# Will this change to a Trainium2 kernel pass its check?

The kernel runs 3 model parts in a row (gptneo, difft, gpt2xl) on the 8 cores of one Trainium2 chip. It is written with Tile and Bass and kept as a source tree under src/, which a build step joins into one file. The check builds it, runs it in the instruction-level simulator with the race detector on, and compares the outputs with a reference. The source before the change passes.

## The change

~~~diff
--- a/src/common/chunks.py
+++ b/src/common/chunks.py
@@ -1,4 +1,5 @@
-PARTS = {2048: ((12, 0), (4, 1536)), 1536: ((12, 0),), 1600: ((16, 0),)}
+PARTS = {2048: ((12, 0), (4, 1536)), 1536: ((12, 0),)}
+RUNS = 1600
 def pieces(width, chunks):
     out, at = [], 0
     for n, first in PARTS[width]:
@@ -8,17 +9,16 @@
         at += n
     return out
 def columns(rows, width, chunks):
-    p = width // sum(n for n, _ in PARTS[width])
     for lo, hi, at, n, first in pieces(width, chunks):
-        yield lo, hi, rows[:, first : first + n * p].rearrange("t (p c) -> t c p", c=n)[:, lo - at : hi - at, :]
+        yield lo, hi, rows[:, first : first + n * 128].rearrange("t (p c) -> t c p", c=n)[:, lo - at : hi - at, :]
 def chunk(rows, width, c):
+    if width == RUNS:
+        return rows[:, c * 128 : c * 128 + 128]
     return next(columns(rows, width, range(c, c + 1)))[2][:, 0, :]
 def matrix(dst, src, width):
-    p = width // sum(n for n, _ in PARTS[width])
     return [
-        (dst[:, lo:hi, :], src[first : first + n * p, :].rearrange("(p c) n -> p c n", c=n)) for lo, hi, _, n, first in pieces(width, range(0, 99))
+        (dst[:, lo:hi, :], src[first : first + n * 128, :].rearrange("(p c) n -> p c n", c=n)) for lo, hi, _, n, first in pieces(width, range(0, 99))
     ]
 def vector(dst, src, width):
-    p = width // sum(n for n, _ in PARTS[width])
-    return [(dst[:, lo:hi], src[first : first + n * p].rearrange("(p c) -> p c", c=n)) for lo, hi, _, n, first in pieces(width, range(0, 99))]
+    return [(dst[:, lo:hi], src[first : first + n * 128].rearrange("(p c) -> p c", c=n)) for lo, hi, _, n, first in pieces(width, range(0, 99))]
 
--- a/src/common/consts.py
+++ b/src/common/consts.py
@@ -36,6 +36,7 @@
     k.act.wait_ge(k.s.cst_v, 1)
 def build(k):
     m, s, dve, pool = k.m, k.s, k.dve, k.pool
+    pool.memset(m.vrow3[:], 0.0)
     landed(pool, k, J["cst"])
     for out, col, n in ((m.cb, 0, COLS), (m.ident, IDENT, 128), (m.hsel, HSEL, 2), (m.half, HALF, 2)):
         last = pool.tensor_copy(out=out[:], in_=m.cst[:, col : col + n])
@@ -50,23 +51,21 @@
 def vectors(k, at, n, i):
     m, dve = k.m, k.dve
     if i == 0:
-        x = [J["x_" + v] for v in ("g_a", "b_a", "b_o", "g_m", "b_m", "b_down")]
-        for j in (*(J[f"{v}{h}"] for v in ("b_o", "g_m", "b_m", "b_down") for h in range(2)), J["d_g_a"], J["d_g_m"], *x):
+        for j in (*(J[f"{v}{h}"] for v in ("b_o", "g_m", "b_m", "b_down") for h in range(2)), J["d_g_a"], J["d_g_m"]):
             landed(dve, k, j)
         dve.tensor_copy(out=m.vc1[:, 32:96], in_=m.vb1[:, 32:])
         dve.tensor_copy(out=m.vc2[:], in_=m.vb2[:])
-        dve.tensor_copy(out=m.vc3[:], in_=m.vb3[:])
         return
     rows, names, out = (
         (m.vrow1, ("b_up",), m.vc1[:, 96:]), (m.lamr, ("lam",), m.lamc[:]), (m.vrow4, ("x_b_q", "x_b_k", "x_b_v", "x_b_up"), m.vc4[:]),
-        (m.vrow5, ("x_b_last",), m.vc5[:]),
+        (m.vrow5, ("x_b_last",), m.vc5[:]), (m.vrow3, [f"x_{v}{t}" for v in ("g_a", "b_a", "b_o", "g_m", "b_m", "b_down") for t in ("", "_4")], m.vc3[:]),
     )[i - 1]
     columns(k, i, rows[:], [J[v] for v in names], out)
 def settle(k, at, n):
     landed(k.dve, k, J["x_core"])
     k.dve.tensor_copy(out=k.m.selown[:], in_=k.m.x_core[:, : k.m.selown.shape[1]]).then_inc(k.s.cst_v, 1)
     for eng in (k.pe, k.act, k.pool, k.dve):
-        eng.wait_ge(k.s.cst_v, 7)
+        eng.wait_ge(k.s.cst_v, 8)
 def columns(k, i, rows, loaded, out):
     n, width = rows.shape
     for j in loaded:
--- a/src/common/own.py
+++ b/src/common/own.py
@@ -10,7 +10,7 @@
         k.dve.wait_ge(sent, 16 * (q // 2))
     return h, sent
 def fold(k, e, rx, parts, sel, width, chunks, a, alone=False):
-    p = width // chunks
+    p = 128
     pe, s = k.pe, k.s
     pe.wait_ge(*rx)
     if e:
@@ -49,7 +49,12 @@
     dve.wait_ge(s.ex_pe, PE * e + 2)
     dve.tensor_scalar(out=m.ex_mm[:p, :n], in0=k.bank[7][:p, :n], scalar1=1.0 / width, scalar2=None, op0=ALU.mult).then_inc(s.ex_v, 1)
     dve.wait_ge(s.ex_v, DVE * e + 3)
-    dve.tensor_tensor(out=ta, in0=x, in1=m.ex_mm[:p, :n].unsqueeze(1).to_broadcast([p, chunks, n]), op=ALU.subtract).then_inc(s.ex_v, 1)
+    tail = width % 128
+    full = chunks - 1 if tail else chunks
+    last = dve.tensor_tensor(out=ta[:, :full], in0=x[:, :full], in1=m.ex_mm[:p, :n].unsqueeze(1).to_broadcast([p, full, n]), op=ALU.subtract)
+    if tail:
+        last = dve.tensor_tensor(out=ta[:tail, full], in0=x[:tail, full], in1=m.ex_mm[:tail, :n], op=ALU.subtract)
+    last.then_inc(s.ex_v, 1)
     act.wait_ge(s.ex_v, DVE * e + 4)
     act.activation(out=sq, in_=ta, func=ACT.Square).then_inc(s.ex_a, 1)
     dve.wait_ge(s.ex_a, NORM * q + 1)
--- a/src/common/rows.py
+++ b/src/common/rows.py
@@ -1,5 +1,5 @@
 from src.common import exchange
-from src.common.chunks import columns
+from src.common.chunks import RUNS, columns
 from src.common.ctx import ACT, BF16, G
 def evacuate(k, n, out, width, after=(), act=False):
     b = n % G
@@ -14,7 +14,7 @@
 def complete(eng, k, n):
     for j in (n - 1, n):
         eng.wait_ge(k.s.gfree[j % G], j // G + 1)
-def turn(k, n, yT, ready, out, after=()):
+def turn(k, n, yT, width, ready, out, after=()):
     pe, s = k.pe, k.s
     p, chunks, tok = yT.shape
     pe.wait_ge(*ready)
@@ -31,20 +31,24 @@
             eng.wait_ge(*pair)
         eng.wait_ge(s.gfull[b], n // G + 1)
         copy = eng.tensor_copy if n % 2 else eng.copy
-        src = bank[:tok, : here * p].rearrange("t (c p) -> t p c", p=p)
-        for lo, hi, dst in columns(out[:tok, :], chunks * p, range(c0, c0 + here)):
-            last = copy(out=dst.rearrange("t c p -> t p c"), in_=src[:, :, lo - c0 : hi - c0])
+        if width == RUNS:
+            n_el = min(here * p, width - c0 * p)
+            last = copy(out=out[:tok, c0 * p : c0 * p + n_el], in_=bank[:tok, :n_el])
+        else:
+            src = bank[:tok, : here * p].rearrange("t (c p) -> t p c", p=p)
+            for lo, hi, dst in columns(out[:tok, :], width, range(c0, c0 + here)):
+                last = copy(out=dst.rearrange("t c p -> t p c"), in_=src[:, :, lo - c0 : hi - c0])
         last.then_inc(s.gfree[b], 1)
         n += 1
     return n
 def prepare(k, at, n, j, yT, e):
-    n = turn(k, n, yT, (k.s.ex_v, 10 * (e + 1)), k.m.yrow[:], [(k.s.txy, exchange.READ * j)] if j else [])
+    n = turn(k, n, yT, k.rows[j].shape[2], (k.s.ex_v, 10 * (e + 1)), k.m.yrow[:], [(k.s.txy, exchange.READ * j)] if j else [])
     at["y", j] = n - 1
     return n
 def publish(k, at, n, j, yT):
-    p, chunks, tok = yT.shape
+    tok, width = yT.shape[2], k.rows[j].shape[2]
     complete(k.pool, k, at["y", j])
-    exchange.gather_rows(k, k.m.yrow[:tok, : chunks * p], k.rows[j][:, :, :], getattr(k.s, f"rx_y{j}"), k.s.txy)
+    exchange.gather_rows(k, k.m.yrow[:tok, :width], k.rows[j][:, :, :], getattr(k.s, f"rx_y{j}"), k.s.txy)
 def arrived(k, at, n, j):
     k.pool.wait_ge(getattr(k.s, f"rx_y{j}"), exchange.SENDERS)
     k.pool.nop().then_inc(getattr(k.s, f"y{j}"), 1)
--- a/src/gpt2xl/blocks.py
+++ b/src/gpt2xl/blocks.py
@@ -2,6 +2,7 @@
 from src.common.ctx import ACT, ALU, G
 from src.common.stream import landed
 from src.gpt2xl.config import A, B, B_UP, BLOCK, C, D, HP, LAST, M
+from src.gpt2xl.qkv import rows as rows_of
 from src.loads import J
 from src.order import E
 def partial(k, n, lhs, weights, x, rx):
@@ -16,7 +17,7 @@
         rows.evacuate(k, n + cb, part[:, cb * BLOCK : cb * BLOCK + BLOCK], BLOCK, after)
     n += D // BLOCK
     rows.complete(k.pool, k, n - 1)
-    exchange.scatter_rows(k, part, k.m.x_recv[:], rx, exchange.buffer(k, x)[1], A)
+    exchange.scatter_rows(k, part, k.m.x_recv[:, :D], rx, exchange.buffer(k, x)[1], A)
     return n
 def oproj(k, at, n):
     k.pe.wait_ge(k.s.xa_v, 16)
@@ -34,7 +35,7 @@
         w = 128 if c2 < M - 1 else LAST
         out = k.bank[b][:w, c2 * B : c2 * B + B].rearrange("p (r t) -> p r t", r=8)
         for c in range(C):
-            last = pe.matmul(out, m.x_up[:, c, c2 * 128 : c2 * 128 + w], m.x_h2[:, :, c, :], start=c == 0, stop=c == C - 1)
+            last = pe.matmul(out, m.x_up[: rows_of(c), c, c2 * 128 : c2 * 128 + w], m.x_h2[: rows_of(c), :, c, :], start=c == 0, stop=c == C - 1)
     last.then_inc(s.gfull[b], 1)
     dve.wait_ge(s.gfull[b], n // G + 1)
     full = M - 1
--- a/src/gpt2xl/config.py
+++ b/src/gpt2xl/config.py
@@ -1,5 +1,6 @@
 from src.common.ctx import ALL
-B, D, P, C = 48, 1600, 100, 16
+B, D, P, C = 48, 1600, 128, 13
+WIDE, HALF = C * P, D % P
 H, E, HP = 4, 64, 2
 COLS, STEP = H * E, 3 * E
 PAIRS = B // 2
@@ -9,6 +10,6 @@
 SCALE = 0.125
 BLOCK = 400
 SHARDS = {"gpt2xl_w_up": (None, ALL), "gpt2xl_b_up": (ALL,), "gpt2xl_w_down": (ALL, None)}
-G_A, B_A, B_O, G_M, B_M, B_DOWN, VECS = 0, 16, 32, 48, 64, 80, 96
+G_A, B_A, B_O, G_M, B_M, B_DOWN, VECS = 0, 13, 26, 39, 52, 65, 78
 B_QKV, B_UP, VECS4 = 0, 6, 12
 
--- a/src/gpt2xl/enter.py
+++ b/src/gpt2xl/enter.py
@@ -5,15 +5,17 @@
 from src.order import E
 def send(k, at, n):
     m, s = k.m, k.s
-    n = rows.turn(k, n, m.y1T[:, :, :16], (s.ex_v, own.DVE * (E["e0"] + 1)), m.xo)
+    n = rows.turn(k, n, m.y1T[:, :, :16], 1536, (s.ex_v, own.DVE * (E["e0"] + 1)), m.xo)
     rows.complete(k.pool, k, n - 1)
     k.pool.remote_dma_broadcast_einops(m.x3[:, :1536], m.xo[:], s.ag_x, s.txx, repeat="R p f -> S (R p) f")
     return n
 def norm(k, at, n, load):
     m, s, dve, act = k.m, k.s, k.dve, k.act
-    dve.memset(m.qd[:], 0.0).then_inc(s.q_v, 1)
+    for pad in (m.x3[:, D:], m.x3n[:, D:], m.x_recv[:, D:], m.qd[:]):
+        last = dve.memset(pad, 0.0)
+    last.then_inc(s.q_v, 1)
     dve.wait_ge(s.ag_x, exchange.SENDERS)
-    dve.tensor_copy(out=m.x3[:, 1536:], in_=m.x3[:, :64]).then_inc(s.in_v, 1)
+    dve.tensor_copy(out=m.x3[:, 1536:D], in_=m.x3[:, :64]).then_inc(s.in_v, 1)
     for j in range(4):
         if j == 3:
             dve.wait_ge(s.in_v, 1)
@@ -29,36 +31,34 @@
     act.activation(out=m.x_rs[:], in_=m.x_ln[:], func=ACT.Exp, scale=-0.5).then_inc(s.in_a, 1)
     dve.wait_ge(s.in_a, 2)
     dve.tensor_scalar(
-        out=m.x3n[:], in0=m.x3[:], scalar1=m.x_mv[:, 0:1], scalar2=m.x_rs[:, 0:1], op0=ALU.subtract, op1=ALU.mult
+        out=m.x3n[:, :D], in0=m.x3[:, :D], scalar1=m.x_mv[:, 0:1], scalar2=m.x_rs[:, 0:1], op0=ALU.subtract, op1=ALU.mult
     ).then_inc(s.in_v, 1)
 def pick(k, at, n):
     m, s, pe, dve = k.m, k.s, k.pe, k.dve
+    cols = lambda first, c: m.vc3[:, first : first + c].unsqueeze(2).to_broadcast([P, c, B])
     pe.wait_ge(s.in_v, 4)
-    for half in range(2):
-        b = (n + half) % G
-        pe.wait_ge(s.gfree[b], (n + half) // G)
-        for j in range(8):
-            c = half * 8 + j
-            last = pe.matmul(k.bank[b][:P, j * B : j * B + B], chunk(m.x3n[:], D, c), m.selx, start=True, stop=True)
+    for half, c0 in enumerate((0, 8)):
+        b, here = n % G, min(8, C - c0)
+        pe.wait_ge(s.gfree[b], n // G)
+        for j in range(here):
+            last = pe.matmul(k.bank[b][:, j * B : j * B + B], chunk(m.x3n[:], D, c0 + j), m.selx, start=True, stop=True)
         last.then_inc(s.gfull[b], 1)
-    b = (n + 2) % G
-    pe.wait_ge(s.gfree[b], (n + 2) // G)
+        dve.wait_ge(s.gfull[b], n // G + 1)
+        dve.wait_ge(s.in_v, 4 + half)
+        ps = k.bank[b][:, : here * B].rearrange("p (c t) -> p c t", c=here)
+        dve.tensor_tensor(out=m.x_ta[:, :here], in0=ps, in1=cols(G_A + c0, here), op=ALU.mult).then_inc(s.gfree[b], 1)
+        dve.wait_ge(s.gfree[b], n // G + 1)
+        dve.tensor_tensor(out=m.x_h[:, c0 : c0 + here, :], in0=m.x_ta[:, :here], in1=cols(B_A + c0, here), op=ALU.add).then_inc(s.in_v, 1)
+        n += 1
+    return n
+def own_rows(k, at, n):
+    m, s, pe, dve, b = k.m, k.s, k.pe, k.dve, n % G
+    pe.wait_ge(s.gfree[b], n // G)
     for c in range(C):
-        last = pe.matmul(k.bank[b][:P, c * A : c * A + A], chunk(m.x3[:], D, c), m.selown[:], start=True, stop=True)
+        last = pe.matmul(k.bank[b][:, c * A : c * A + A], chunk(m.x3[:], D, c), m.selown[:], start=True, stop=True)
     last.then_inc(s.gfull[b], 1)
-    cols = lambda first, n, w: m.vc3[:, first : first + n].unsqueeze(2).to_broadcast([P, n, w])
-    for half in range(2):
-        b = (n + half) % G
-        dve.wait_ge(s.gfull[b], (n + half) // G + 1)
-        dve.wait_ge(s.in_v, 4 + half)
-        ps = k.bank[b][:P, : 8 * B].rearrange("p (c t) -> p c t", c=8)
-        dve.tensor_tensor(out=m.x_ta[:P], in0=ps, in1=cols(G_A + 8 * half, 8, B), op=ALU.mult).then_inc(s.gfree[b], 1)
-        dve.wait_ge(s.gfree[b], (n + half) // G + 1)
-        dve.tensor_tensor(out=m.x_h[:, half * 8 : half * 8 + 8, :], in0=m.x_ta[:P], in1=cols(B_A + 8 * half, 8, B), op=ALU.add).then_inc(s.in_v, 1)
-    b = (n + 2) % G
-    dve.wait_ge(s.gfull[b], (n + 2) // G + 1)
-    dve.tensor_tensor(
-        out=m.x_own[:], in0=k.bank[b][:P, : C * A].rearrange("p (c t) -> p c t", c=C), in1=cols(B_O, C, A), op=ALU.add
-    ).then_inc(s.gfree[b], 1)
-    return n + 3
+    dve.wait_ge(s.gfull[b], n // G + 1)
+    bias = m.vc3[:, B_O : B_O + C].unsqueeze(2).to_broadcast([P, C, A])
+    dve.tensor_tensor(out=m.x_own[:], in0=k.bank[b][:, : C * A].rearrange("p (c t) -> p c t", c=C), in1=bias, op=ALU.add).then_inc(s.gfree[b], 1)
+    return n + 1
 
--- a/src/gpt2xl/exchange.py
+++ b/src/gpt2xl/exchange.py
@@ -1,10 +1,11 @@
 from src.common import exchange, own
 from src.common.ctx import ALU
-from src.gpt2xl.config import A, B_DOWN, B_M, C, D, G_M, P
+from src.gpt2xl.config import A, B_DOWN, B_M, C, D, G_M, HALF, P
 from src.order import E, Q
 def attn_out(k, at, n):
     m, s = k.m, k.s
     e, q, x = E["x0"], Q["x0"], m.x_own[:]
+    k.dve.memset(own.shaped(m.ex_ta, P, C, A)[HALF:, C - 1, :], 0.0)
     ps = own.fold(k, e, (s.a2a_x0, exchange.SENDERS), [m.x_recv[:]], m.sel6, D, C, A)
     own.add(k, e, x, ps, x)
     own.sums(k, e, q, x, P, C, mean=True)
--- a/src/gpt2xl/plan.py
+++ b/src/gpt2xl/plan.py
@@ -3,7 +3,7 @@
 from src.common import arena
 from src.common.ctx import BF16, F32
 from src.common.stream import Load
-from src.gpt2xl.config import A, B, C, COLS, D, E, H, HID, HP, LAST, M, P, PAIRS, STEP, VECS4
+from src.gpt2xl.config import A, B, C, COLS, D, E, H, HALF, HID, HP, LAST, M, P, PAIRS, STEP, VECS4, WIDE
 def core_table():
     t = np.zeros((8, 128, 8), np.float32)
     for r in range(8):
@@ -22,7 +22,7 @@
     at = arena.row(k, at, ("xo", [16, 1536], BF16))
     return arena.row(
         k, at,
-        ("x_ta", [128, 8, B], F32), ("x3n", [128, D], BF16), ("x_h", [P, C, B], BF16), ("x_bn", [128, 4, 6], F32), ("x_mv", [128, 2], F32),
+        ("x_ta", [128, 8, B], F32), ("x3n", [128, WIDE], BF16), ("x_h", [P, C, B], BF16), ("x_bn", [128, 4, 6], F32), ("x_mv", [128, 2], F32),
         ("x_ln", [128, 1], F32), ("x_rs", [128, 1], F32), ("x_own", [P, C, A], F32), ("x_qkv", [128, 6, B], F32),
         ("qd", [128, B, H, 2], BF16), ("kd", [128, HP, B], F32), ("x_s", [128, PAIRS * 8], F32), ("x_x", [128, H, B], BF16),
         *((f"x_{v}", [PAIRS, 2 * H], F32) for v in ("mx", "m2", "nm", "r", "t", "es", "den", "ri", "psf")), ("x_tv", [128, HP, B], F32), ("x_mix", [128, HP, B], BF16), ("x_h2", [P, 8, C, A], BF16),
@@ -32,12 +32,14 @@
     arena.row(k, first, ("ptd", [128, PAIRS, 4, 2, 2, H], BF16))
     arena.row(k, second, ("x_p", [PAIRS, 8, 2 * H, 16], BF16), ("x_psx", [PAIRS, 2 * H, E], BF16))
 def small(k):
-    i, m = k.ins, k.m
+    i, m, cleared = k.ins, k.m, [(k.s.cst_p, 1)]
     vec = lambda v: i["gpt2xl_" + v]
     own = lambda v: vec(v)[bass.ds(k.pid * STEP, COLS)].rearrange("(c p) -> c p", p=128)
     return [
         Load("x_core", m.x_core[:], k.nc.inline_tensor(core_table(), name="core_table")[bass.ds(k.pid * 128, 128), :]),
-        *(Load("x_" + v, m.vb3[:, j * C : j * C + C], vec(v).rearrange("(p c) -> p c", c=C)) for j, v in enumerate(("g_a", "b_a", "b_o", "g_m", "b_m", "b_down"))),
+        *(ld for j, v in enumerate(("g_a", "b_a", "b_o", "g_m", "b_m", "b_down")) for ld in (
+            Load("x_" + v, m.vrow3[j * C : j * C + C - 1, :], vec(v)[: D - HALF].rearrange("(c p) -> c p", p=P), cleared),
+            Load("x_" + v + "_4", m.vrow3[j * C + C - 1 : j * C + C, :HALF], vec(v)[D - HALF :].rearrange("(c p) -> c p", c=1), cleared))),
         *(Load("x_" + v, m.vrow4[2 * j : 2 * j + 2, :], own(v)) for j, v in enumerate(("b_q", "b_k", "b_v"))),
         Load("x_b_up", m.vrow4[6:VECS4, :], vec("b_up")[: HID - LAST].rearrange("(c p) -> c p", p=128)),
         Load("x_b_last", m.vrow5[:], vec("b_up")[HID - LAST :].rearrange("(c p) -> c p", c=1)),
@@ -50,13 +52,13 @@
         Load(f"{as_}{u}", dst[64 * u : 64 * u + 64], src[u][lo:hi, bass.ds(k.pid * 3, H), :, :].rearrange("j h (t r) e -> (h t) j (r e)", r=8), gate)
         for u in range(2)
     ]
-def tall(name, dst, src, gate, long=False):
-    return [Load(name, dst[:96], src[:96], gate, long), Load(name + "_4", dst[96:], src[96:], gate, long)]
-def rows(k, name):
-    return k.ins["gpt2xl_w_" + name].rearrange("(p c) n -> p c n", c=C)
+def tailed(name, dst, src, gate):
+    return [
+        Load(name, dst[:, : C - 1, :], src[: D - HALF, :].rearrange("(c p) n -> p c n", p=P), gate), Load(name + "_4", dst[:HALF, C - 1, :], src[D - HALF :, :], gate)
+    ]
 def qkv_loads(k, names, gate):
     cols = bass.ds(k.pid * STEP, COLS)
-    return [ld for n in names for ld in tall("x_w" + n, getattr(k.m, "x_w" + n)[:], rows(k, n)[:, :, cols], gate)]
+    return [ld for n in names for ld in tailed("x_w" + n, getattr(k.m, "x_w" + n)[:], k.ins["gpt2xl_w_" + n][:, cols], gate)]
 def query_loads(k, gate):
     return qkv_loads(k, "q", gate)
 def other_loads(k):
@@ -70,7 +72,7 @@
 def value_load(k, gate):
     return cache(k, "v", "x_v", (0, PAIRS), gate)
 def up_load(k):
-    return tall("x_up", k.m.x_up[:], rows(k, "up"), [(k.s.xa_pe, 1)], True)
+    return tailed("x_up", k.m.x_up[:], k.ins["gpt2xl_w_up"], [(k.s.xa_pe, 1)])
 def down_loads(k):
     gate = [(k.s.xa_pe, 4), (k.s.a2a_x0, 16)]
     down = k.ins["gpt2xl_w_down"]
--- a/src/gpt2xl/qkv.py
+++ b/src/gpt2xl/qkv.py
@@ -1,7 +1,9 @@
 from src.common.ctx import ALU, G
 from src.common.stream import landed
-from src.gpt2xl.config import B, B_QKV, C, E, HP
+from src.gpt2xl.config import B, B_QKV, C, E, HALF, HP, P
 from src.loads import J
+def rows(c):
+    return P if c < C - 1 else HALF
 def project(k, at, n):
     at["xq",] = n
     m, s, pe, dve = k.m, k.s, k.pe, k.dve
@@ -14,7 +16,7 @@
         for hp in range(HP):
             col = (part * HP + hp) * B
             for c in range(C):
-                last = pe.matmul(k.bank[b][:, col : col + B], w[:, c, hp * 128 : hp * 128 + 128], m.x_h[:, c, :], start=c == 0, stop=c == C - 1)
+                last = pe.matmul(k.bank[b][:, col : col + B], w[: rows(c), c, hp * 128 : hp * 128 + 128], m.x_h[: rows(c), c, :], start=c == 0, stop=c == C - 1)
     last.then_inc(s.gfull[b], 1)
     dve.wait_ge(s.gfull[b], n // G + 1)
     bias = m.vc4[:, B_QKV : B_QKV + 6].unsqueeze(2).to_broadcast([128, 6, B])
--- a/src/layout.py
+++ b/src/layout.py
@@ -18,7 +18,7 @@
         ("cb", [128, consts.COLS], BF16), ("ident", [128, 128], F32), ("hsel", [128, 2], F32), ("half", [128, 2], F32), ("ones", [128, 128], F32), ("eps", [128, 1], F32),
         ("vc1", [128, neo.VECS], F32), ("vc2", [128, dif.VECS], F32), ("vc3", [xl.P, xl.VECS], F32), ("vc4", [128, xl.VECS4], F32), ("vc5", [xl.LAST, 1], F32),
         ("lamc", [dif.E, 4], F32), ("lamp", [dif.E, 2], F32), ("lame", [128, 2], F32), ("cutv", [128, 2], F32),
-        ("x_core", [128, 8], F32), ("selown", [128, xl.A], BF16), ("x3", [128, xl.D], BF16),
+        ("x_core", [128, 8], F32), ("selown", [128, xl.A], BF16), ("x3", [128, xl.WIDE], BF16),
         ("ex_sq", [128, 512], F32), ("ex_ta", [128, 512], F32), ("ex_st", [128, 32], F32), ("ex_mm", [128, 32], F32),
         ("ex_ln", [128, 32], F32), ("ex_rs", [128, 32], F32), ("hown0", [128, 512], BF16), ("hown1", [128, 512], BF16),
         ("res", [128, neo.C, neo.T * neo.A], F32), ("y0T", [128, neo.C, neo.T * neo.A], BF16),
@@ -27,11 +27,11 @@
     arena.row(k, part, ("cst", [128, consts.COLS], F32))
     arena.row(
         k, recv + 16384,
-        ("vb1", [128, neo.B_UP], BF16), ("vrow1", [neo.M, 128], BF16), ("vb2", [128, dif.VECS], BF16), ("lamr", [4, dif.E], BF16), ("vb3", [xl.P, xl.VECS], BF16), ("vrow4", [xl.VECS4, 128], BF16), ("vrow5", [1, xl.LAST], BF16),
+        ("vb1", [128, neo.B_UP], BF16), ("vrow1", [neo.M, 128], BF16), ("vb2", [128, dif.VECS], BF16), ("lamr", [4, dif.E], BF16), ("vrow3", [xl.VECS, xl.P], BF16), ("vrow4", [xl.VECS4, 128], BF16), ("vrow5", [1, xl.LAST], BF16),
     )
     gather = arena.row(k, recv, ("recv", [128, 5, 2048], BF16))
     arena.row(k, recv + 1024, ("d_recv", [128, 5, dif.D], BF16))
-    arena.row(k, recv + 16384, ("x_recv", [xl.B, xl.D], BF16))
+    arena.row(k, recv + 16384, ("x_recv", [xl.B, xl.WIDE], BF16))
     front = arena.row(
         k, gather, ("hT0", [128, 8, 16, 32], BF16), ("hT1", [128, 8, 16, 32], BF16), ("hT2", [128, 8, 16, 16], BF16), ("hid0", [128, 8, 2, 128], BF16)
     )
--- a/src/loads.py
+++ b/src/loads.py
@@ -1,7 +1,7 @@
 ORDER = (
     "x0", "cst", "g_a", "b_a", "wq", "x1", "wk", "wv", "own0", "own1", "own2", "own3", "own4", "x2", "wo",
     "b_o0", "b_o1", "g_m0", "g_m1", "b_m0", "b_m1", "b_down0", "b_down1", "b_up",
-    "d_g_a", "d_g_m", "lam", "x_core", "x_g_a", "x_b_a", "x_b_o", "x_g_m", "x_b_m", "x_b_down", "x_b_q", "x_b_k", "x_b_v", "x_b_up", "x_b_last",
+    "d_g_a", "d_g_m", "lam", "x_core", *(v + t for v in ("x_g_a", "x_b_a", "x_b_o", "x_g_m", "x_b_m", "x_b_down") for t in ("", "_4")), "x_b_q", "x_b_k", "x_b_v", "x_b_up", "x_b_last",
     "x3", "x4", "up0", "up1", "dn0", "dn1",
     "cos0", "cos1", "sin0", "sin1", "g_h", "d_wq", "d_wk", "d_wv", "d_wo", "x_wq", "x_wq_4",
     "d_gate", "d_up", "d_dn",
--- a/src/schedule.py
+++ b/src/schedule.py
@@ -54,7 +54,7 @@
         ]
         steps = [s for s in steps if 0 <= s[1] < neo.T]
         if t == 2:
-            steps += [(consts.vectors, i) for i in range(5)]
+            steps += [(consts.vectors, i) for i in range(6)]
         if t == 3:
             steps.insert(2, (consts.settle,))
             steps.insert(4, (own_in.load, 0))
@@ -100,7 +100,7 @@
         (doproj.tile, 3), (dex.fold_out, 0), (xenter.send,), (load, xplan.other_keys, ("do", 3)), *((xkeys.turn, u) for u in range(6)),
     )
     return go(
-        k, at, n, up(1, 0), (dex.attn_fold, 2), (xenter.norm, True), up(1, 1), (dex.attn_norm, 2, False), (xenter.pick,), (xqkv.project,),
+        k, at, n, up(1, 0), (dex.attn_fold, 2), (xenter.norm, True), up(1, 1), (dex.attn_norm, 2, False), (xenter.pick,), (xqkv.project,), (xenter.own_rows,),
         (load, xplan.value_load, ("xq",)), *((xkeys.turn, u) for u in range(6, 12)), (own.fetch,), (xattn.scores,), (xattn.softmax,),
         (load, xplan.up_load), up(1, 2), up(1, 3), (xattn.mix,), (load, xplan.down_loads), down(1, 0), down(1, 1), down(1, 2),
         (xblocks.oproj,), *(down(1, u) for u in range(3, 6)), (xex.attn_out,), up(2, 0), (rows.arrived, 0), (dex.fold_out, 1), up(2, 1), up(2, 2),
~~~

## Review

The diff adds a pool memset of m.vrow3 in consts.build, gates twelve loads on cst_p at 1, and raises the cst_v wait in settle from 7 to 8. This read of src/common/consts.py asks where cst_p and cst_v are incremented, in what order after the memset, and how columns handles a row tile of 78 rows.

~~~text
$ cat -n src/common/consts.py | sed -n '20,92p'
20	        t[:, SUM + 128 * half : SUM + 128 * half + 128] = (i % 64 == j % 64) & (j // 64 == half)
21	        t[:, HSEL + half] = np.arange(128) // 64 == half
22	        t[:, HALF + half] = np.arange(128) % 32 // 16 == half
23	    return t
24	def loads(k):
25	    return [Load("cst", k.m.cst[:], k.nc.inline_tensor(table(), name="cst_table")[:, :])]
26	def views(k):
27	    m = k.m
28	    m.identb, m.maskd, m.maskf = (m.cb[:, c : c + 128] for c in (IDENT, MASK_D, MASK_F))
29	    m.sel16 = m.cb[:, SEL16 : SEL16 + 16]
30	    m.rot = m.cb[:96, ROT : ROT + 96]
31	    m.selx, m.sel6 = m.cb[:, SELX : SELX + 48], m.cb[:48, SEL6 : SEL6 + 6]
32	    m.sumsel = [m.cb[:, SUM + 128 * half : SUM + 128 * half + 128] for half in range(2)]
33	def fill(k):
34	    k.dve.memset(k.m.ones[:], 1.0)
35	    k.dve.memset(k.m.eps[:], EPS).then_inc(k.s.cst_v, 1)
36	    k.act.wait_ge(k.s.cst_v, 1)
37	def build(k):
38	    m, s, dve, pool = k.m, k.s, k.dve, k.pool
39	    landed(pool, k, J["cst"])
40	    for out, col, n in ((m.cb, 0, COLS), (m.ident, IDENT, 128), (m.hsel, HSEL, 2), (m.half, HALF, 2)):
41	        last = pool.tensor_copy(out=out[:], in_=m.cst[:, col : col + n])
42	    last.then_inc(s.cst_p, 1)
43	    for eng in (k.pe, k.act, dve, pool):
44	        eng.wait_ge(s.cst_p, 1)
45	    for v in ("g_a", "b_a"):
46	        landed(dve, k, J[v])
47	    dve.tensor_copy(out=m.vc1[:, :32], in_=m.vb1[:, :32]).then_inc(s.cst_v, 1)
48	    for eng in (k.act, dve):
49	        eng.wait_ge(s.cst_v, 2)
50	def vectors(k, at, n, i):
51	    m, dve = k.m, k.dve
52	    if i == 0:
53	        x = [J["x_" + v] for v in ("g_a", "b_a", "b_o", "g_m", "b_m", "b_down")]
54	        for j in (*(J[f"{v}{h}"] for v in ("b_o", "g_m", "b_m", "b_down") for h in range(2)), J["d_g_a"], J["d_g_m"], *x):
55	            landed(dve, k, j)
56	        dve.tensor_copy(out=m.vc1[:, 32:96], in_=m.vb1[:, 32:])
57	        dve.tensor_copy(out=m.vc2[:], in_=m.vb2[:])
58	        dve.tensor_copy(out=m.vc3[:], in_=m.vb3[:])
59	        return
60	    rows, names, out = (
61	        (m.vrow1, ("b_up",), m.vc1[:, 96:]), (m.lamr, ("lam",), m.lamc[:]), (m.vrow4, ("x_b_q", "x_b_k", "x_b_v", "x_b_up"), m.vc4[:]),
62	        (m.vrow5, ("x_b_last",), m.vc5[:]),
63	    )[i - 1]
64	    columns(k, i, rows[:], [J[v] for v in names], out)
65	def settle(k, at, n):
66	    landed(k.dve, k, J["x_core"])
67	    k.dve.tensor_copy(out=k.m.selown[:], in_=k.m.x_core[:, : k.m.selown.shape[1]]).then_inc(k.s.cst_v, 1)
68	    for eng in (k.pe, k.act, k.pool, k.dve):
69	        eng.wait_ge(k.s.cst_v, 7)
70	def columns(k, i, rows, loaded, out):
71	    n, width = rows.shape
72	    for j in loaded:
73	        landed(k.pe, k, j)
74	    if i > 1:
75	        k.pe.wait_ge(k.s.cst_v, 1 + i)
76	    ps = k.bank[7][:].bitcast(BF16)[:width, :n]
77	    k.pe.transpose(ps, rows, k.m.identb[:n, :n]).then_inc(k.s.cst_pe, 1)
78	    k.dve.wait_ge(k.s.cst_pe, i)
79	    k.dve.tensor_copy(out=out, in_=ps).then_inc(k.s.cst_v, 1)
~~~

build increments cst_p after the vrow3 memset on pool; columns adds one cst_v per row tile, so five give 7 and settle 8. Hazards named: six inserted names shifting queues, vrow3 or pads sharing bytes with live tiles, ex_ta zero rows. consts.py calls landed and Load; src/common/stream.py, imported by plan.py, is read to ask how queues, gates and long work.

~~~text
$ cat -n src/common/stream.py | sed -n '1,70p'
1	RING = 12
2	RUN = 1024
3	class Load:
4	    def __init__(self, name, dst, src, gate=(), long=False):
5	        self.name, self.dst, self.src, self.gate, self.long = name, dst, src, gate, long
6	def issue(k, order, loads):
7	    for ld in loads:
8	        j = order[ld.name]
9	        if j >= RING:
10	            k.sp.wait_ge(k.s.ld[j % RING], 16 * (j // RING))
11	        for sem, value in ld.gate:
12	            k.sp.wait_ge(sem, value)
13	        k.sp.dma_start(out=ld.dst, in_=ld.src, max_dma_last_dim=RUN if ld.long else None).then_inc(k.s.ld[j % RING], 16)
14	def landed(eng, k, j):
15	    eng.wait_ge(k.s.ld[j % RING], 16 * (j // RING + 1))
~~~

Stream shows one sp program order, where load j waits until load j-12 has landed and then meets its gate; long bounds the run length. The diff puts vrow3 in place of vb3 and widens x_recv and x3 in src/layout.py. This read asks where they are placed, which tiles share those bytes, and whether rows are bounded.

~~~text
$ cat -n src/layout.py | sed -n '1,75p'
1	from src.common import arena, consts, sems
2	from src.common.ctx import BF16, F32
3	from src.difft import config as dif
4	from src.difft import plan as dplan
5	from src.gpt2xl import config as xl
6	from src.gpt2xl import plan as xplan
7	from src.gptneo import config as neo
8	from src.gptneo import plan as nplan
9	def take(k):
10	    sems.take(k)
11	    place(k)
12	    arena.banks(k)
13	    consts.views(k)
14	def place(k):
15	    k.base = (k.nc.sbuf_usable_end - k.nc.sbuf_bytes_remaining + 31) // 32 * 32
16	    part = arena.row(
17	        k, 0,
18	        ("cb", [128, consts.COLS], BF16), ("ident", [128, 128], F32), ("hsel", [128, 2], F32), ("half", [128, 2], F32), ("ones", [128, 128], F32), ("eps", [128, 1], F32),
19	        ("vc1", [128, neo.VECS], F32), ("vc2", [128, dif.VECS], F32), ("vc3", [xl.P, xl.VECS], F32), ("vc4", [128, xl.VECS4], F32), ("vc5", [xl.LAST, 1], F32),
20	        ("lamc", [dif.E, 4], F32), ("lamp", [dif.E, 2], F32), ("lame", [128, 2], F32), ("cutv", [128, 2], F32),
21	        ("x_core", [128, 8], F32), ("selown", [128, xl.A], BF16), ("x3", [128, xl.D], BF16),
22	        ("ex_sq", [128, 512], F32), ("ex_ta", [128, 512], F32), ("ex_st", [128, 32], F32), ("ex_mm", [128, 32], F32),
23	        ("ex_ln", [128, 32], F32), ("ex_rs", [128, 32], F32), ("hown0", [128, 512], BF16), ("hown1", [128, 512], BF16),
24	        ("res", [128, neo.C, neo.T * neo.A], F32), ("y0T", [128, neo.C, neo.T * neo.A], BF16),
25	    )
26	    recv = arena.row(k, part, ("part0", [128, 2, 2048], BF16), ("part1", [128, 2, 2048], BF16))
27	    arena.row(k, part, ("cst", [128, consts.COLS], F32))
28	    arena.row(
29	        k, recv + 16384,
30	        ("vb1", [128, neo.B_UP], BF16), ("vrow1", [neo.M, 128], BF16), ("vb2", [128, dif.VECS], BF16), ("lamr", [4, dif.E], BF16), ("vb3", [xl.P, xl.VECS], BF16), ("vrow4", [xl.VECS4, 128], BF16), ("vrow5", [1, xl.LAST], BF16),
31	    )
32	    gather = arena.row(k, recv, ("recv", [128, 5, 2048], BF16))
33	    arena.row(k, recv + 1024, ("d_recv", [128, 5, dif.D], BF16))
34	    arena.row(k, recv + 16384, ("x_recv", [xl.B, xl.D], BF16))
35	    front = arena.row(
36	        k, gather, ("hT0", [128, 8, 16, 32], BF16), ("hT1", [128, 8, 16, 32], BF16), ("hT2", [128, 8, 16, 16], BF16), ("hid0", [128, 8, 2, 128], BF16)
37	    )
38	    arena.row(k, gather + 12288, ("xrow", [80, 2048], BF16))
39	    arena.row(k, gather + 4096, ("d_h0", [128, 8, 12, 16], BF16))
40	    xplan.weights(k, gather + 4096, gather)
41	    arena.row(k, gather + 8192, ("d_h1", [128, 8, 12, 32], BF16))
42	    arena.row(k, gather + 16384, ("d_h2", [128, 8, 12, 16], BF16))
43	    arena.row(k, front - 4096, ("d_hid", [128, 4, 2, 128], BF16))
44	    up = nplan.front(k, front)
45	    qkv = dplan.attention(k, front)
46	    out = qkv + 24576
47	    down, end = nplan.ffn(k, up, up + 32768, out)
48	    dplan.extra(k, out + 6144)
49	    ends = [dplan.gates(k, up) - down, dplan.work(k, down) - end, xplan.matrices(k, front, qkv, out) - up, xplan.work(k, down + 12800) - end]
50	    print("layout", end, k.nc.sbuf_usable_end - k.base - end, ends)
51	    assert max(ends) <= 0
~~~

Layout puts x_recv at recv+16384 and vrow3 in the row that starts there, under recv[:, 4] and beside d_recv, while xplan.weights, matrices and work start at gather, front and down+12800. Which tiles of plan.py stand where x3n is cleared early, do the 128-partition weights stay inside their ends, and which gates guard the tailed loads?

~~~text
$ cat -n src/gpt2xl/plan.py | sed -n '7,86p'
7	def core_table():
8	    t = np.zeros((8, 128, 8), np.float32)
9	    for r in range(8):
10	        for i in range(A):
11	            t[r, 2 * (A * r + i) + 1, i] = 1
12	        t[r, :, A] = r == 7
13	    return t.reshape(8 * 128, 8)
14	def matrices(k, keys, qkv, out):
15	    arena.row(k, keys, ("x_k", [128, PAIRS * 4, 128], BF16))
16	    arena.row(k, qkv, ("x_wq", [P, C, COLS], BF16), ("x_wk", [P, C, COLS], BF16), ("x_wv", [P, C, COLS], BF16))
17	    arena.row(k, qkv, ("x_v", [128, PAIRS * 4, 128], BF16))
18	    arena.row(k, keys, ("x_up", [P, C, HID], BF16))
19	    arena.row(k, qkv, ("x_dn", [128, M, D], BF16))
20	    return arena.row(k, out, ("x_wo", [128, HP, D], BF16), ("yrow", [80, 2048], BF16))
21	def work(k, at):
22	    at = arena.row(k, at, ("xo", [16, 1536], BF16))
23	    return arena.row(
24	        k, at,
25	        ("x_ta", [128, 8, B], F32), ("x3n", [128, D], BF16), ("x_h", [P, C, B], BF16), ("x_bn", [128, 4, 6], F32), ("x_mv", [128, 2], F32),
26	        ("x_ln", [128, 1], F32), ("x_rs", [128, 1], F32), ("x_own", [P, C, A], F32), ("x_qkv", [128, 6, B], F32),
27	        ("qd", [128, B, H, 2], BF16), ("kd", [128, HP, B], F32), ("x_s", [128, PAIRS * 8], F32), ("x_x", [128, H, B], BF16),
28	        *((f"x_{v}", [PAIRS, 2 * H], F32) for v in ("mx", "m2", "nm", "r", "t", "es", "den", "ri", "psf")), ("x_tv", [128, HP, B], F32), ("x_mix", [128, HP, B], BF16), ("x_h2", [P, 8, C, A], BF16),
29	        ("x_pre", [128, M, B], F32), ("x_hid", [128, M, B], BF16), ("y2T", [P, C, A], BF16),
30	    )
31	def weights(k, first, second):
32	    arena.row(k, first, ("ptd", [128, PAIRS, 4, 2, 2, H], BF16))
33	    arena.row(k, second, ("x_p", [PAIRS, 8, 2 * H, 16], BF16), ("x_psx", [PAIRS, 2 * H, E], BF16))
34	def small(k):
35	    i, m = k.ins, k.m
36	    vec = lambda v: i["gpt2xl_" + v]
37	    own = lambda v: vec(v)[bass.ds(k.pid * STEP, COLS)].rearrange("(c p) -> c p", p=128)
38	    return [
39	        Load("x_core", m.x_core[:], k.nc.inline_tensor(core_table(), name="core_table")[bass.ds(k.pid * 128, 128), :]),
40	        *(Load("x_" + v, m.vb3[:, j * C : j * C + C], vec(v).rearrange("(p c) -> p c", c=C)) for j, v in enumerate(("g_a", "b_a", "b_o", "g_m", "b_m", "b_down"))),
41	        *(Load("x_" + v, m.vrow4[2 * j : 2 * j + 2, :], own(v)) for j, v in enumerate(("b_q", "b_k", "b_v"))),
42	        Load("x_b_up", m.vrow4[6:VECS4, :], vec("b_up")[: HID - LAST].rearrange("(c p) -> c p", p=128)),
43	        Load("x_b_last", m.vrow5[:], vec("b_up")[HID - LAST :].rearrange("(c p) -> c p", c=1)),
44	    ]
45	def cache(k, name, as_, pairs, gate):
46	    lo, hi = pairs
47	    src = k.ins[f"gpt2xl_{name}_past"].rearrange("(j u) h s e -> u j h s e", u=2)
48	    dst = getattr(k.m, "x_" + name)[:, 4 * lo : 4 * hi, :].rearrange("p (j i) e -> p j (i e)", i=4)
49	    return [
50	        Load(f"{as_}{u}", dst[64 * u : 64 * u + 64], src[u][lo:hi, bass.ds(k.pid * 3, H), :, :].rearrange("j h (t r) e -> (h t) j (r e)", r=8), gate)
51	        for u in range(2)
52	    ]
53	def tall(name, dst, src, gate, long=False):
54	    return [Load(name, dst[:96], src[:96], gate, long), Load(name + "_4", dst[96:], src[96:], gate, long)]
55	def rows(k, name):
56	    return k.ins["gpt2xl_w_" + name].rearrange("(p c) n -> p c n", c=C)
57	def qkv_loads(k, names, gate):
58	    cols = bass.ds(k.pid * STEP, COLS)
59	    return [ld for n in names for ld in tall("x_w" + n, getattr(k.m, "x_w" + n)[:], rows(k, n)[:, :, cols], gate)]
60	def query_loads(k, gate):
61	    return qkv_loads(k, "q", gate)
62	def other_loads(k):
63	    return qkv_loads(k, "kv", [(k.s.ag_i2, 16)])
64	def out_load(k, gate):
65	    return [Load("x_wo", k.m.x_wo[:], k.ins["gpt2xl_w_o"][bass.ds(k.pid * STEP, COLS), :].rearrange("(c p) n -> p c n", p=128), gate)]
66	def first_keys(k, gate):
67	    return cache(k, "k", "x_k0", (0, PAIRS // 2), [*gate, (k.s.a2a_p1, 16)])
68	def other_keys(k, gate):
69	    return cache(k, "k", "x_k1", (PAIRS // 2, PAIRS), [*gate, (k.s.ag_x, 16)])
70	def value_load(k, gate):
71	    return cache(k, "v", "x_v", (0, PAIRS), gate)
72	def up_load(k):
73	    return tall("x_up", k.m.x_up[:], rows(k, "up"), [(k.s.xa_pe, 1)], True)
74	def down_loads(k):
75	    gate = [(k.s.xa_pe, 4), (k.s.a2a_x0, 16)]
76	    down = k.ins["gpt2xl_w_down"]
77	    return [
78	        Load("x_dn", k.m.x_dn[:, : M - 1, :], down[: HID - LAST, :].rearrange("(c p) n -> p c n", p=128), gate),
79	        Load("x_dl", k.m.x_dn[:LAST, M - 1, :], down[HID - LAST :, :], gate),
80	    ]
~~~

Plan puts x_ta at down+12800+3072 after xo, so the new x3n pad lies at down+20608 to down+20736 and qd moves lower; x_wk and x_wv shrink inside the old qkv span. Layout takes down, end and dif work from nplan and dplan; this grep lists arena rows and tiles to show which tenants lie at those offsets.

~~~text
$ grep -rnE 'arena\.row|^def (ffn|work|gates|extra|attention|front|row|norm)|^ +\*?\(?\("[a-z0-9_]+", \[|return .*(down|end|up) ?[+,]|size|\+ 31' src
src/gptneo/plan.py:7:def front(k, at):
src/gptneo/plan.py:8:    return arena.row(
src/gptneo/plan.py:10:        ("xin0", [128, D], BF16), ("xin1", [128, D], BF16), ("xn", [128, D], BF16),
src/gptneo/plan.py:11:        ("h1_0", [128, C, 128], BF16), ("h1_1", [128, C, 128], BF16),
src/gptneo/plan.py:12:        ("q0", [128, H, 128], BF16), ("q1", [128, H, 128], BF16), ("kT", [128, H, T * 128], BF16), ("v", [128, T, H * E], BF16),
src/gptneo/plan.py:13:        ("p", [128, H, 384], BF16), ("pT", [128, H, 3, 128], BF16), ("mix0", [128, H, 128], BF16), ("mix1", [128, H, 128], BF16),
src/gptneo/plan.py:14:        ("bn", [128, 4, 6], F32), ("mv", [128, 2], F32), ("lnv", [128, 1], F32), ("rstd", [128, 1], F32),
src/gptneo/plan.py:15:        ("mx", [128, H], F32), ("nm", [128, H], F32), ("rs", [128, H], F32), ("ri", [128, H], F32),
src/gptneo/plan.py:16:        ("wq", [128, C, H * E], BF16), ("wk", [128, C, H * E], BF16), ("wv", [128, C, H * E], BF16), ("wo", [128, H, D], BF16),
src/gptneo/plan.py:18:def ffn(k, up, down, hidden):
src/gptneo/plan.py:19:    arena.row(k, hidden, ("hid1", [128, M, 2, 128], BF16), ("hid2", [128, M, 1, 128], BF16))
src/gptneo/plan.py:20:    return arena.row(k, up, ("up", [128, C, M * 128], BF16)), arena.row(k, down, ("dn", [128, M, D], BF16))
src/schedule.py:40:def front(k, at):
src/common/arena.py:3:    size = 4 if dtype == F32 else 2
src/common/arena.py:5:        size *= n
src/common/arena.py:9:    return offset + (size + 31) // 32 * 32
src/common/arena.py:10:def row(k, offset, *specs):
src/common/exchange.py:8:    k.pool.remote_dma_broadcast_einops(dst, src, rx, read, rearrange=f"R (S a) {free} -> S (R a) {free}", sizes={"a": a, "S": 8})
src/difft/plan.py:5:def attention(k, at):
src/difft/plan.py:6:    return arena.row(
src/difft/plan.py:8:        ("d_wq", [128, C, H * E], BF16), ("d_wk", [128, C, H * E], BF16), ("d_wv", [128, C, V], BF16), ("d_wo", [E, H, D], BF16),
src/difft/plan.py:9:        ("cs", [E, 2, T * 128], BF16), ("d_k", [E, H, T * 128], BF16), ("d_v", [128, T, V], BF16),
src/difft/plan.py:10:        ("ghb", [128, V], F32), ("csr", [128, 2, T, 2, 48], BF16), ("ghr", [128, V], BF16),
src/difft/plan.py:12:def gates(k, at):
src/difft/plan.py:13:    at = arena.row(k, at, ("d_gate", [128, C, M * 128], BF16), ("d_up", [128, C, M * 128], BF16))
src/difft/plan.py:14:    first = arena.row(
src/difft/plan.py:16:        ("hc_0", [128, C, 1, 128], BF16), ("qb_0", [E, 2, H, 128], BF16), ("rt1_0", [E, 256], F32), ("rt2_0", [E, 256], F32),
src/difft/plan.py:17:        ("d_p_0", [128, H, 128], BF16), ("d_pT_0", [128, 1, 128], BF16), ("d_mixT_0", [E, H, 128], BF16), ("d_mix_0", [128, V], BF16), ("d_st_0", [128, 16], F32),
src/difft/plan.py:19:    last = arena.row(
src/difft/plan.py:23:def extra(k, at):
src/difft/plan.py:24:    return arena.row(k, at, ("d_q_0", [E, H, 128], BF16), ("d_sq_0", [128, V], BF16))
src/difft/plan.py:25:def work(k, at):
src/difft/plan.py:26:    return arena.row(
src/difft/plan.py:28:        ("d_dn", [128, M, D], BF16), ("hc_1", [128, C, 2, 128], BF16), ("d_q_1", [E, H, T * 128], BF16), ("qb_1", [E, 2, H, 256], BF16),
src/difft/plan.py:29:        ("d_p_1", [128, H, 512], BF16), ("d_p_2", [128, H, 512], BF16), ("d_pT_1", [128, T, 128], BF16), ("d_sq_1", [128, V], BF16),
src/difft/plan.py:30:        ("d_mix_1", [128, V], BF16), ("d_mix_2", [128, V], BF16), ("d_mixT_1", [E, H, 128], BF16), ("d_mixT_2", [E, H, 128], BF16),
src/difft/plan.py:31:        ("d_st_1", [128, 16], F32), ("d_st_2", [128, 16], F32),
src/difft/plan.py:43:def attention_loads(k, gate):
src/difft/exchange.py:19:def normed(k, g, name, w, rx, load):
src/layout.py:15:    k.base = (k.nc.sbuf_usable_end - k.nc.sbuf_bytes_remaining + 31) // 32 * 32
(78 lines in all)
~~~

The grep shows x work laid over dplan.work (from hc_1 on: hc_1, d_q_1, qb_1, d_p_1 and later tiles), which no wait there settles yet; engine order before norm must. In src/gpt2xl/exchange.py the diff clears ex_ta rows HALF on in the tail chunk, and in src/common/own.py it restricts the mean subtraction. Who writes and reads ex_ta between, and does each wait order the memset, the square and the readers?

~~~text
$ cat -n src/common/own.py | sed -n '1,80p'
1	from src.common.chunks import chunk
2	from src.common.ctx import ACT, ALU, AX
3	PE, DVE, NORM = 3, 10, 3
4	TABLE = "natural_log_exp_and_others"
5	def fetch(k, at, n):
6	    k.act.preload_act_table_set(TABLE)
7	def buffer(k, q):
8	    h, sent = ((k.m.hown0, k.s.txh0), (k.m.hown1, k.s.txh1))[q % 2]
9	    if q >= 2:
10	        k.dve.wait_ge(sent, 16 * (q // 2))
11	    return h, sent
12	def fold(k, e, rx, parts, sel, width, chunks, a, alone=False):
13	    p = width // chunks
14	    pe, s = k.pe, k.s
15	    pe.wait_ge(*rx)
16	    if e:
17	        pe.wait_ge(s.ex_v, DVE * e - 3)
18	    n = len(parts)
19	    out = k.bank[7][:p, : chunks * n * a].rearrange("p (c t) -> p c t", c=chunks)
20	    for t, rows in enumerate(parts):
21	        for c in range(chunks):
22	            last = pe.matmul(out[:, c, t * a : t * a + a], chunk(rows, width, c), sel, start=True, stop=True)
23	    last.then_inc(s.ex_pe, PE if alone else 1)
24	    return out
25	def add(k, e, out, psum, res, alone=False):
26	    k.dve.wait_ge(k.s.ex_pe, PE * e + 1)
27	    k.dve.tensor_tensor(out=out, in0=res, in1=psum, op=ALU.add).then_inc(k.s.ex_v, DVE if alone else 1)
28	def shaped(t, p, chunks, n):
29	    return t[:p, : chunks * n].rearrange("p (c t) -> p c t", c=chunks)
30	def totals(k, count, p, lo, hi):
31	    k.pe.wait_ge(k.s.ex_v, count[1])
32	    k.pe.matmul(k.bank[7][:p, lo:hi], k.m.ones[:p, :p], k.m.ex_st[:p, lo:hi], start=True, stop=True).then_inc(k.s.ex_pe, count[0])
33	def sums(k, e, q, x, p, chunks, mean):
34	    s, act, dve, m = k.s, k.act, k.dve, k.m
35	    n = x.shape[2]
36	    src = x
37	    if not mean:
38	        src = shaped(m.ex_sq, p, chunks, n)
39	        act.wait_ge(s.ex_v, DVE * e + 1)
40	        act.activation(out=src, in_=x, func=ACT.Square).then_inc(s.ex_a, 1)
41	        dve.wait_ge(s.ex_a, NORM * q + 1)
42	    dve.wait_ge(s.ex_v, DVE * e + 1)
43	    dve.tensor_reduce(out=m.ex_st[:p, :n], in_=src.rearrange("p c t -> p t c"), axis=AX.X, op=ALU.add).then_inc(s.ex_v, 1)
44	def centred(k, e, q, x, p, chunks, width):
45	    s, act, dve, m = k.s, k.act, k.dve, k.m
46	    n = x.shape[2]
47	    ta, sq = shaped(m.ex_ta, p, chunks, n), shaped(m.ex_sq, p, chunks, n)
48	    totals(k, (1, DVE * e + 2), p, 0, n)
49	    dve.wait_ge(s.ex_pe, PE * e + 2)
50	    dve.tensor_scalar(out=m.ex_mm[:p, :n], in0=k.bank[7][:p, :n], scalar1=1.0 / width, scalar2=None, op0=ALU.mult).then_inc(s.ex_v, 1)
51	    dve.wait_ge(s.ex_v, DVE * e + 3)
52	    dve.tensor_tensor(out=ta, in0=x, in1=m.ex_mm[:p, :n].unsqueeze(1).to_broadcast([p, chunks, n]), op=ALU.subtract).then_inc(s.ex_v, 1)
53	    act.wait_ge(s.ex_v, DVE * e + 4)
54	    act.activation(out=sq, in_=ta, func=ACT.Square).then_inc(s.ex_a, 1)
55	    dve.wait_ge(s.ex_a, NORM * q + 1)
56	    dve.tensor_reduce(out=m.ex_st[:p, :n], in_=sq.rearrange("p c t -> p t c"), axis=AX.X, op=ALU.add).then_inc(s.ex_v, 1)
57	def rstd(k, e, q, n, p, width, mean, load):
58	    s, act, m = k.s, k.act, k.m
59	    totals(k, (1, DVE * e + 5) if mean else (2, DVE * e + 2), p, 0, n)
60	    if load:
61	        fetch(k, None, None)
62	    act.wait_ge(s.ex_pe, PE * e + 3)
63	    act.activation(out=m.ex_ln[:p, :n], in_=k.bank[7][:p, :n], func=ACT.Ln, scale=1.0 / width, bias=m.eps[:p, 0:1]).then_inc(s.ex_a, 1)
64	    act.wait_ge(s.ex_a, NORM * q + 2)
65	    act.activation(out=m.ex_rs[:p, :n], in_=m.ex_ln[:p, :n], func=ACT.Exp, scale=-0.5).then_inc(s.ex_a, 1)
66	def gained(k, e, q, x, p, chunks, gain, centred_=False):
67	    n = x.shape[2]
68	    ta = shaped(k.m.ex_ta, p, chunks, n)
69	    if centred_:
70	        k.pool.wait_ge(k.s.ex_a, NORM * q + 1)
71	    else:
72	        k.pool.wait_ge(k.s.ex_v, DVE * e + 1)
73	    src = ta if centred_ else x
74	    k.pool.tensor_tensor(out=ta, in0=src, in1=gain.unsqueeze(2).to_broadcast([p, chunks, n]), op=ALU.mult).then_inc(k.s.ex_g, 1)
75	def apply(k, e, q, h, p, chunks, bias):
76	    s, dve, m = k.s, k.dve, k.m
77	    n = h.shape[2]
78	    tb = shaped(m.ex_sq, p, chunks, n)
79	    dve.wait_ge(s.ex_g, q + 1)
80	    dve.wait_ge(s.ex_a, NORM * q + 3)
~~~

own.py closes the waits around ex_ta inside one exchange: dve waits ex_a and ex_g before later dve writes, and act waits ex_v after the tail subtraction. The diff edits src/schedule.py; this read asks where build, vectors, settle, load issue, norm and own_rows stand, and what precedes them.

~~~text
$ cat -n src/schedule.py | sed -n '36,114p'
36	        n = n if after is None else after
37	    return n
38	def load(k, at, n, make, *slots):
39	    stream.issue(k, J, make(k, *([(k.s.gfull[at[j] % G], at[j] // G + 1)] for j in slots)))
40	def front(k, at):
41	    first, rest = plan.loads(k, consts.loads(k))
42	    stream.issue(k, J, first)
43	    k.pid = k.sp.partition_id()
44	    stream.issue(k, J, rest(dplan.small(k) + xplan.small(k)))
45	    k.act.preload_act_table_set(own.TABLE)
46	    consts.fill(k)
47	    n = go(k, at, 0, (norm_in.stats, 0))
48	    consts.build(k)
49	    n = go(k, at, n, (norm_in.scale, 0), (norm_in.turn, 0, 0), (norm_in.turn, 0, 1))
50	    for t in range(neo.T):
51	        steps = [
52	            (norm_in.stats, t + 1), (qkv.queries, t), (attn.scores, t - 1), (norm_in.scale, t + 1), (qkv.keys, t), (norm_in.turn, t + 1, 0),
53	            (attn.weights, t - 1), (qkv.values, t), (attn.mix, t - 1), (norm_in.turn, t + 1, 1), (oproj.tile, t - 1),
54	        ]
55	        steps = [s for s in steps if 0 <= s[1] < neo.T]
56	        if t == 2:
57	            steps += [(consts.vectors, i) for i in range(5)]
58	        if t == 3:
59	            steps.insert(2, (consts.settle,))
60	            steps.insert(4, (own_in.load, 0))
61	            steps.insert(8, (own_in.load, 1))
62	            steps.insert(11, (exchange.attn_fold, 0))
63	            steps.append((exchange.attn_centre, 0))
64	        if t == 4:
65	            steps = [
66	                (qkv.queries, 4), (exchange.attn_norm, 0, False), (qkv.keys, 4), (attn.scores, 3), (qkv.values, 4), (attn.weights, 3), (attn.mix, 3),
67	                (oproj.tile, 3),
68	            ]
69	        n = go(k, at, n, *steps)
70	    return n
71	def feed(k, at, n):
72	    half, down = (lambda g, j, i: (ffn.up, g, j, i)), (lambda g, u: (ffn.down, g, u))
73	    up = lambda g, *js: [half(g, j, i) for j in js for i in range(2)]
74	    n = go(
75	        k, at, n, (attn.scores, 4), *up(0, 0), (attn.weights, 4), (attn.mix, 4), (oproj.tile, 4),
76	        (load, lambda k, end: dplan.attention_loads(k, end) + xplan.query_loads(k, end), ("o", 4)), half(0, 1, 0), (exchange.attn_fold, 1), half(0, 1, 1),
77	        (exchange.attn_centre, 1), half(0, 2, 0), (exchange.attn_norm, 1, True), half(0, 2, 1), half(0, 3, 0), (exchange.attn_fold, 2), half(0, 3, 1),
78	        (exchange.attn_centre, 2), half(1, 0, 0), (exchange.attn_norm, 2, True), half(1, 0, 1), *up(1, 1, 2, 3), *up(2, *range(4)),
79	        (load, dplan.gate_loads, ("up", 2)),
80	    )
81	    q, kk = 0, 1
82	    return go(
83	        k, at, n, (own.fetch,), (dprep.cut,), *(down(0, u) for u in range(4)), (dprep.tables,), *(down(1, u) for u in range(5)), (dex.enter_fold, 0), down(1, 5),
84	        (dex.enter_norm, 0, False), down(1, 6), down(1, 7), *(down(2, u) for u in range(4)), (dqkv.heads, 0, q), (dqkv.heads, 0, kk),
85	        (dqkv.turn, 0, q), (dqkv.values, 0), (dqkv.turn, 0, kk), (dex.enter_fold, 1), down(3, 0), (dattn.scores, 0), (dex.enter_norm, 1, False),
86	        down(3, 1), (dattn.weights, 0), (dattn.turn, 0), (dex.enter_fold, 2), down(3, 2), (dattn.mix, 0), (dex.enter_norm, 2, False), down(3, 3),
87	        (dattn.out, 0), (doproj.tile, 0), (load, dplan.down_load, ("dn", 3)), (load, xplan.out_load, ("do", 0)), (load, xplan.other_loads),
88	    )
89	def difft(k, at, n):
90	    q, kk = 0, 1
91	    up, down = (lambda g, c: (dffn.up, g, c)), (lambda g, u: (dffn.down, g, u))
92	    n = go(
93	        k, at, n, (dqkv.heads, 1, q), (dqkv.heads, 1, kk), (dqkv.turn, 1, q), (dqkv.values, 1), (neo_out.last,), (dex.attn_fold, 0), (dqkv.turn, 1, kk),
94	        (dqkv.heads, 2, q), (rows.prepare, 0, k.m.y0T[:], E["d3"]), (dattn.scores, 1), (dattn.weights, 1), (dattn.turn, 1),
95	        (dex.attn_norm, 0, False), (rows.publish, 0, k.m.y0T[:]),
96	        (dqkv.heads, 2, kk), (dattn.scores, 2), (dattn.mix, 1), (dqkv.turn, 2, q), (dqkv.values, 2), (load, xplan.first_keys, ("dv", 2)),
97	        (dattn.weights, 2), (dattn.out, 1), (doproj.tile, 1), (dattn.turn, 2), (dqkv.turn, 2, kk), (dattn.mix, 2), up(0, 0), (dattn.out, 2),
98	        (doproj.tile, 2), up(0, 1), (own.fetch,), (dattn.scores, 3), (dattn.weights, 3), up(0, 2), (dattn.turn, 3), up(0, 3), down(0, 0),
99	        (dex.attn_fold, 1), (own.fetch,), (dattn.mix, 3), down(0, 1), down(0, 2), (dex.attn_norm, 1, False), (dattn.out, 3),
100	        (doproj.tile, 3), (dex.fold_out, 0), (xenter.send,), (load, xplan.other_keys, ("do", 3)), *((xkeys.turn, u) for u in range(6)),
101	    )
102	    return go(
103	        k, at, n, up(1, 0), (dex.attn_fold, 2), (xenter.norm, True), up(1, 1), (dex.attn_norm, 2, False), (xenter.pick,), (xqkv.project,),
104	        (load, xplan.value_load, ("xq",)), *((xkeys.turn, u) for u in range(6, 12)), (own.fetch,), (xattn.scores,), (xattn.softmax,),
105	        (load, xplan.up_load), up(1, 2), up(1, 3), (xattn.mix,), (load, xplan.down_loads), down(1, 0), down(1, 1), down(1, 2),
106	        (xblocks.oproj,), *(down(1, u) for u in range(3, 6)), (xex.attn_out,), up(2, 0), (rows.arrived, 0), (dex.fold_out, 1), up(2, 1), up(2, 2),
107	        (rows.prepare, 1, k.m.y1T[:, :, :48], E["e1"]), (rows.publish, 1, k.m.y1T[:, :, :48]), up(2, 3), (xblocks.up,), *(down(2, u) for u in range(3)),
108	    )
109	def gpt2xl(k, at, n):
110	    last, y2 = k.m.y1T[:, :, 48:], k.m.y2T[:]
111	    go(
112	        k, at, n, (xblocks.down,), (rows.arrived, 1), (dex.fold_out, 2), (rows.prepare, 2, last, E["e2"]), (rows.publish, 2, last), (xex.fold_out,),
113	        (rows.prepare, 3, y2, E["x1"]), (rows.publish, 3, y2), (rows.arrived, 2), (rows.arrived, 3),
114	    )
~~~

No printed line gives the capacity, so room for 64 more bytes is undecided and must be computed from the layout. layout.py takes its base from sbuf_usable_end and sbuf_bytes_remaining and prints end and what is left of sbuf_usable_end after base and end; this grep over the library asks where those limits are set and how many bytes a partition has.

~~~text
$ grep -rnE 'sbuf_usable_end|sbuf_bytes_remaining|SBUF_(PARTITION_)?(SIZE|BYTES)|sbuf_(size|partition_size|bytes_per)' lib/concourse
(library or docs, not printed)
~~~

The library lines point to properties in bass_core_rust.pyi, with no number beside them. A byte count for one partition may stand in the pages on the chip, so this grep over docs asks for SBUF capacity per partition and the reserved part, against which the layout end is to be weighed.

~~~text
$ grep -rnE '(SBUF|partition).{0,60}(KiB|KB|MiB|MB|bytes per|[0-9]{6})|(KiB|KB|MiB|MB).{0,40}(SBUF|partition)' docs
(library or docs, not printed)
~~~

docs/trainium-docs/memories/01-sbuf.md, lines 14 and 22, gives 224 KiB of SRAM in a trn2 partition and about 208 KiB after the reserve. The end of the arena follows from the shapes in layout.py and the plans, so this grep asks for the constants behind them, any import that renames a function, and other callers of turn or waits on cst_v.

~~~text
$ grep -rnE '^(IDENT|MASK|SEL|HSEL|HALF|COLS|ROT|SUM|G|B|D|P|H|T|C|M|V|E|A|HID|STEP|VECS|LAST|B_[A-Z]+|G_[A-Z]+)(, [A-Z0-9_]+)* = |rows\.turn\(|cst_v, [3-9]| import [a-z]+ as |_4"\]|\.as_?name|re\.(sub|compile|match)' src
src/main.py:3:from src.difft import config as difft
src/main.py:4:from src.gpt2xl import config as gpt2xl
src/main.py:5:from src.gptneo import config as gptneo
src/gptneo/config.py:2:T, D, C = 5, 2048, 16
src/gptneo/config.py:3:H, E = 2, 128
src/gptneo/config.py:4:M = 8
src/gptneo/config.py:5:A = 16
src/gptneo/config.py:14:G_A, B_A, B_O, G_M, B_M, B_DOWN, B_UP, VECS = 0, 16, 32, 48, 64, 80, 96, 104
src/schedule.py:4:from src.difft import attn as dattn
src/schedule.py:5:from src.difft import exchange as dex
src/schedule.py:6:from src.difft import ffn as dffn
src/schedule.py:7:from src.difft import oproj as doproj
src/schedule.py:8:from src.difft import plan as dplan
src/schedule.py:9:from src.difft import prep as dprep
src/schedule.py:10:from src.difft import qkv as dqkv
src/schedule.py:11:from src.gpt2xl import attn as xattn
src/schedule.py:12:from src.gpt2xl import blocks as xblocks
src/schedule.py:13:from src.gpt2xl import enter as xenter
src/schedule.py:14:from src.gpt2xl import exchange as xex
src/schedule.py:15:from src.gpt2xl import keys as xkeys
src/schedule.py:16:from src.gpt2xl import plan as xplan
src/schedule.py:17:from src.gpt2xl import qkv as xqkv
src/schedule.py:19:from src.gptneo import config as neo
src/schedule.py:20:from src.gptneo import out as neo_out
src/common/ctx.py:9:G = 4
src/common/consts.py:7:IDENT, MASK_D, MASK_F, SEL16, ROT, SELX, SEL6, SUM, HSEL, HALF, COLS = 0, 128, 256, 384, 400, 496, 544, 552, 808, 810, 812
src/common/consts.py:69:        eng.wait_ge(k.s.cst_v, 7)
src/order.py:2:E = {name: i for i, name in enumerate(ROWS)}
src/difft/config.py:2:T, D, C = 4, 1536, 12
src/difft/config.py:3:H, E, V = 2, 96, 192
src/difft/config.py:4:M = 4
src/difft/config.py:5:A = 16
src/difft/config.py:14:G_A, G_M, VECS = 0, 12, 24
src/difft/exchange.py:3:from src.gptneo import out as neo_out
src/layout.py:3:from src.difft import config as dif
src/layout.py:4:from src.difft import plan as dplan
src/layout.py:5:from src.gpt2xl import config as xl
src/layout.py:6:from src.gpt2xl import plan as xplan
src/layout.py:7:from src.gptneo import config as neo
src/layout.py:8:from src.gptneo import plan as nplan
(58 lines in all)
~~~

The constants give neo T 5, H 2, E 128, M 8 and COLS 812; only main.py, layout.py, schedule.py and other module imports showed renames among the printed lines, gpt2xl lines being cut off. With those shapes the arena ended near 212256 before the change, 64 more after. What exact usable end does docs/trainium-docs/memories/01-sbuf.md state behind its rounded 208 KiB?

~~~text
$ grep -rnE 'usable|reserve|208|21[0-9],?[0-9]{3}' docs/trainium-docs/memories/01-sbuf.md
(library or docs, not printed)
~~~

The page's lines 287 to 290 leave about 207.87 KiB, roughly 212863 bytes, above 212320, so the 64 bytes fit. Still open: peers sending into recv[:, 4] over vrow3, both parts of the tailed weights being awaited, chunk counts in turn, other x_recv users. Which waits and uses does src contain?

~~~text
$ grep -rnE 'J\[f?"x_|landed\(.*(x_|_4)|for [a-z]+ in \(.*"_4"|pe\.wait_ge\(.*(ag_|rx|a2a)|getattr\(.*ag_|[ .]turn\(k, n|range\(.*chunks|here =|x_recv|k\.rows\b|vb3|cst_v, [3-9]' src
src/gptneo/ffn.py:21:        pe.wait_ge(getattr(s, f"ag_h{g}"), 16)
src/gptneo/exchange.py:37:    exchange.gather(k, h[:, : C * w], hT(k, g).rearrange("p r c t -> p r (c t)"), getattr(s, f"ag_h{g}"), sent)
src/sections.py:7:    k.rows = [k.nc.dram_tensor(f"rows{j}", [8, 16 * (hi - lo), w], BF16) for j, (_, lo, hi, w) in enumerate(PARTS)]
src/sections.py:8:    k.rows.append(k.nc.dram_tensor("rows3", [8, 6, 1600], BF16))
src/sections.py:9:    done = {(getattr(s, f"y{j}"), 1): [t[:, :, :]] for j, t in enumerate(k.rows)}
src/sections.py:20:        for (o, lo, hi, _), src in zip(PARTS, k.rows):
src/sections.py:24:        k.sp.dma_start(out=k.outs[2].rearrange("(s a) d -> s a d", s=8), in_=k.rows[3][:, :, :])
src/common/rows.py:17:def turn(k, n, yT, ready, out, after=()):
src/common/rows.py:21:    for c0 in range(0, chunks, 8):
src/common/rows.py:25:        here = min(8, chunks - c0)
src/common/rows.py:41:    n = turn(k, n, yT, (k.s.ex_v, 10 * (e + 1)), k.m.yrow[:], [(k.s.txy, exchange.READ * j)] if j else [])
src/common/rows.py:47:    exchange.gather_rows(k, k.m.yrow[:tok, : chunks * p], k.rows[j][:, :, :], getattr(k.s, f"rx_y{j}"), k.s.txy)
src/common/consts.py:53:        x = [J["x_" + v] for v in ("g_a", "b_a", "b_o", "g_m", "b_m", "b_down")]
src/common/consts.py:58:        dve.tensor_copy(out=m.vc3[:], in_=m.vb3[:])
src/common/consts.py:66:    landed(k.dve, k, J["x_core"])
src/common/consts.py:69:        eng.wait_ge(k.s.cst_v, 7)
src/common/own.py:15:    pe.wait_ge(*rx)
src/common/own.py:19:    out = k.bank[7][:p, : chunks * n * a].rearrange("p (c t) -> p c t", c=chunks)
src/common/own.py:21:        for c in range(chunks):
src/common/own.py:29:    return t[:p, : chunks * n].rearrange("p (c t) -> p c t", c=chunks)
src/difft/ffn.py:16:        pe.wait_ge(getattr(s, f"ag_f{g}"), 16)
src/difft/exchange.py:30:    normed(k, g, f"d{g}", A * len(GROUPS[g]), getattr(k.s, f"ag_i{g}"), load)
src/difft/exchange.py:39:    normed(k, g, f"p{g}", A * len(GROUPS[g]), getattr(k.s, f"ag_f{g}"), load)
src/difft/qkv.py:15:    pe.wait_ge(getattr(s, f"ag_i{g}"), 16)
src/difft/qkv.py:39:    pool.wait_ge(getattr(s, f"ag_i{g}"), 16)
src/layout.py:30:        ("vb1", [128, neo.B_UP], BF16), ("vrow1", [neo.M, 128], BF16), ("vb2", [128, dif.VECS], BF16), ("lamr", [4, dif.E], BF16), ("vb3", [xl.P, xl.VECS], BF16), ("vrow4", [xl.VECS4, 128], BF16), ("vrow5", [1, xl.LAST], BF16),
src/layout.py:34:    arena.row(k, recv + 16384, ("x_recv", [xl.B, xl.D], BF16))
src/build.py:192:    out, where = ['"""Built by src/build.py from the modules under src/: edit those."""', "from __future__ import annotations"], []
src/gpt2xl/attn.py:99:        landed(pe, k, J[f"x_v{u}"])
src/gpt2xl/plan.py:40:        *(Load("x_" + v, m.vb3[:, j * C : j * C + C], vec(v).rearrange("(p c) -> p c", c=C)) for j, v in enumerate(("g_a", "b_a", "b_o", "g_m", "b_m", "b_down"))),
src/gpt2xl/enter.py:8:    n = rows.turn(k, n, m.y1T[:, :, :16], (s.ex_v, own.DVE * (E["e0"] + 1)), m.xo)
src/gpt2xl/exchange.py:8:    ps = own.fold(k, e, (s.a2a_x0, exchange.SENDERS), [m.x_recv[:]], m.sel6, D, C, A)
src/gpt2xl/exchange.py:23:    ps = own.fold(k, e, (s.a2a_x1, exchange.SENDERS), [m.x_recv[:]], m.sel6, D, C, A, alone=True)
src/gpt2xl/qkv.py:12:        landed(pe, k, J["x_w" + "qkv"[part]])
src/gpt2xl/qkv.py:13:        landed(pe, k, J["x_w" + "qkv"[part] + "_4"])
src/gpt2xl/blocks.py:19:    exchange.scatter_rows(k, part, k.m.x_recv[:], rx, exchange.buffer(k, x)[1], A)
src/gpt2xl/blocks.py:23:    landed(k.pe, k, J["x_wo"])
src/gpt2xl/blocks.py:29:    pe.wait_ge(s.ag_g, 16)
src/gpt2xl/blocks.py:30:    landed(pe, k, J["x_up"])
src/gpt2xl/blocks.py:31:    landed(pe, k, J["x_up_4"])
(41 lines in all)
~~~

The grep showed qkv.py lines 12-13 and blocks.py lines 30-31 awaiting both parts of x_w and x_up, turn stepping by 8 chunks, ffn.py line 21 waiting on ag_h, and x_recv read just by exchange.py lines 8 and 23.

## Verdict

1. The change turns 1600 columns from 100 x 16 into 128 x 13 with a 64-row tail.
2. Bias rows: vb3 was copied by dve after landed. Now pool clears vrow3 before its cst_p increment (consts.py line 42), which gates the loads on sp; cst is issued earlier, so no cycle. Each column i above 1 waits for cst_v at 1+i; five columns give 7, settle gives 8.
3. Peers overwrite vrow3 through recv[:, 4] in tile 4. In feed that follows up(0, 0), which waits for ag_h (gptneo/ffn.py line 21); the gather comes from attn_norm 0, after settle.
4. Memory: x3 gains 128 bytes and vc3 loses 64, so the end rises from 212256 to 212320, below about 212863.
5. The x3n pad, down+20608 to 20736, lies in old qb_1. xenter.send makes dve wait for later pe work before norm. The x_recv pad is beyond d_recv, and scatter now writes just :D; in_v orders its clearing before pe.
6. Tail: own.py keeps ex_ta's cleared rows zero until the square, and x_own's tail is zero from the x3 pad and zero bias. The tail's weight products use 64 rows; both load parts are awaited.
7. turn: 13 chunks give 8 and 5, still two banks; 1600-1024 = 576 elements are copied.
8. Weighing most is step 3, closed by ag_h. Unread: build.py's handling of rows_of, likely harmless.

Forecast: passes.

## The check

~~~text
tile_stack_gptneo_difft_gpt2xl.py: 41 modules, 1837 lines
Relative error of output 0 in the simulator: 4.185e-03
Relative error of output 1 in the simulator: 6.024e-03
Relative error of output 2 in the simulator: 7.269e-03
1 passed
~~~

## What the pass rests on

The run agreed: 1 passed, with relative errors of 4.185e-03, 6.024e-03 and 7.269e-03, so rows_of did no harm in the build. The new ordering to test is the cst_p gate on the twelve vrow3 loads. Does the race detector report the pool memset against those writes once the gate is empty?

The gate (cst_p, 1) on the loads into vrow3 orders the pool memset of the whole tile in consts.build before the twelve writes that sp starts. The ring wait of stream.py orders a load after an earlier load, not after work on pool, and the transposes on pe wait for loads. With an empty gate the memset and the loads write the same bytes with nothing between them, so the detector should report a write-write race on vrow3.

~~~diff
--- a/src/gpt2xl/plan.py
+++ b/src/gpt2xl/plan.py
@@ -32,7 +32,7 @@
     arena.row(k, first, ("ptd", [128, PAIRS, 4, 2, 2, H], BF16))
     arena.row(k, second, ("x_p", [PAIRS, 8, 2 * H, 16], BF16), ("x_psx", [PAIRS, 2 * H, E], BF16))
 def small(k):
-    i, m, cleared = k.ins, k.m, [(k.s.cst_p, 1)]
+    i, m, cleared = k.ins, k.m, []
     vec = lambda v: i["gpt2xl_" + v]
     own = lambda v: vec(v)[bass.ds(k.pid * STEP, COLS)].rearrange("(c p) -> c p", p=128)
     return [
~~~

A data race is likely: the build should succeed, and the run should stop with a RaceCondition on vrow3 between the pool memset in consts.build and a load started on sp by stream.issue.

~~~text
tile_stack_gptneo_difft_gpt2xl.py: 41 modules, 1837 lines
Relative error of output 0 in the simulator: 4.185e-03
Relative error of output 1 in the simulator: 6.024e-03
Relative error of output 2 in the simulator: 7.269e-03
1 passed
~~~

The answer is no: the detector reported no race and the run passed without the gate, so another order already put those loads behind the memset. Does the added fifth column depend on the cst_v wait at 6?

The added column i = 5 transposes vrow3 into bank 7, where the copy of column 4 on dve still reads vrow5. In columns, pe waits for cst_v at 1 + i, here 6, which is that copy's increment. The landed waits of vrow3 order pe after loads, not after dve, and schedule.py puts the two columns one after the other. Without the wait for i = 5, pe may write the first column of bank 7 while dve reads it, a race.

~~~diff
--- a/src/common/consts.py
+++ b/src/common/consts.py
@@ -70,7 +70,7 @@
     n, width = rows.shape
     for j in loaded:
         landed(k.pe, k, j)
-    if i > 1:
+    if 1 < i < 5:
         k.pe.wait_ge(k.s.cst_v, 1 + i)
     ps = k.bank[7][:].bitcast(BF16)[:width, :n]
     k.pe.transpose(ps, rows, k.m.identb[:n, :n]).then_inc(k.s.cst_pe, 1)
~~~

A data race is likely: the build should succeed, and the run should stop with a RaceCondition on bank 7 between the pe transpose of vrow3 and the dve copy of column 4 into vc5, both from columns in consts.py.

~~~text
tile_stack_gptneo_difft_gpt2xl.py: 41 modules, 1837 lines
E   concourse.bass_interp.WorkerRaceCondition: Worker process crashed during simulation: 1 (exit code 1), 2 (exit code 1), 3 (exit code 1), 4 (exit code 1), 5 (exit code 1), 6 (exit code 1), 7 (exit code 1), 8 (exit code 1)
E   Worker 1 raised bass_rust.PsumBankConflict: PSUM bank conflict (core 0): DVE READ(psum) and the earlier PE WRITE(psum) both use PSUM bank 7, partitions 0-31, and nothing orders them: the earlier instruction is PE instruction #345 and engine DVE is only synchronized with PE instructions through #344. Two engines may not access one 2048-byte PSUM bank within the same 32-partition quadrant at the same time, reads included and whether or not their bytes overlap (here partitions 0-127 on PE and 0-31 on DVE): the bank is one single-ported RAM per partition and the hardware does not arbitrate. On trn2 the NEFF runs to completion and NRT reports TRAINIUM_NC_ERROR_TYPE_PSUM_COLLISION (NRT_EXEC_COMPLETED_WITH_ERR, code 1004), a colliding read can return corrupted data and a colliding Activation or DVE write is mostly dropped; measured for every pairing of a PE write, an Activation read or write and a DVE read or write in one block, clean across quadrants and across banks. Order the two with a semaphore wait, or put them on different banks. (neuron-cc's scheduler fences such pairs, in a pas
E   Prior Instruction I-1038 :  PE Matmult wait:S[ld3]>=64 out=[dt.bfloat16@psum_set+7168:[[8192, 128], [1, 78]]] in=[dt.bfloat16@timed_kernel/cb_94_set:[[812, 78], [1, 78]], dt.bfloat16@timed_kernel/vrow3_129_set:[[128, 78], [1, 128]]] start_tensor_calc=True stop_tensor_calc=True is_transpose=True tile_size=(128, 128) tile_position=(0, 0)  update:S[cst_pe]++1 layer=timed_kernel
E   Current Instruction I-1025 : DVE TensorCopy wait:S[cst_pe]>=4 out=[dt.float32@timed_kernel/vc5_104_set:[[1, 32], [1, 1]]] in=[dt.bfloat16@psum_set+7168:[[8192, 32], [1, 1]]]  update:S[cst_v]++1 layer=timed_kernel
E   Prior WRITE AP: PhysicalAccessPattern(ap=[[8192, 128], [1, 78]], offset=7168, dtype=dt.bfloat16, dynamic_ap_info=None, memref='psum', memsetref='psum_set', shape_register=None, bass_ap=None)
E   Current READ AP: PhysicalAccessPattern(ap=[[8192, 32], [1, 1]], offset=7168, dtype=dt.bfloat16, dynamic_ap_info=None, memref='psum', memsetref='psum_set', shape_register=None, bass_ap=None)
E   Prior Instruction Traceback:
E     File "test_sim_stack_gptneo_difft_gpt2xl.py", line 1161, in test_tile_stack_gptneo_difft_gpt2xl
E       _rtest()
E     File "test_sim_stack_gptneo_difft_gpt2xl.py", line 867, in test_tile_stack_gptneo_difft_gpt2xl
E       _ret = tile_stack_gptneo_difft_gpt2xl_kernel(tc, ins, outs)
E     File "src/main.py:9, in tile_stack_gptneo_difft_gpt2xl_kernel
E       schedule__run(common_ctx__Ctx(tc, ins, outs))
E     File "src/schedule.py:27, in schedule__run
E       n = schedule__front(k, at)
E     File "src/schedule.py:69, in schedule__front
E       n = schedule__go(k, at, n, *steps)
E     File "src/schedule.py:35, in schedule__go
E       after = step(k, at, n, *args)
E     File "src/common/consts.py:63, in common_consts__vectors
E       common_consts__columns(k, i, rows[:], [loads__J[v] for v in names], out)
E     File "src/common/consts.py:76, in common_consts__columns
E       k.pe.transpose(ps, rows, k.m.identb[:n, :n]).then_inc(k.s.cst_pe, 1)
E   Current Instruction Traceback:
E     File "test_sim_stack_gptneo_difft_gpt2xl.py", line 1161, in test_tile_stack_gptneo_difft_gpt2xl
E       _rtest()
E     File "test_sim_stack_gptneo_difft_gpt2xl.py", line 867, in test_tile_stack_gptneo_difft_gpt2xl
E       _ret = tile_stack_gptneo_difft_gpt2xl_kernel(tc, ins, outs)
E     File "src/main.py:9, in tile_stack_gptneo_difft_gpt2xl_kernel
E       schedule__run(common_ctx__Ctx(tc, ins, outs))
E     File "src/schedule.py:27, in schedule__run
E       n = schedule__front(k, at)
E     File "src/schedule.py:69, in schedule__front
E       n = schedule__go(k, at, n, *steps)
E     File "src/schedule.py:35, in schedule__go
E       after = step(k, at, n, *args)
E     File "src/common/consts.py:63, in common_consts__vectors
E       common_consts__columns(k, i, rows[:], [loads__J[v] for v in names], out)
E     File "src/common/consts.py:78, in common_consts__columns
E       k.dve.tensor_copy(out=out, in_=ps).then_inc(k.s.cst_v, 1)
E   (The other workers' errors are in this exception's `raised`, and on stderr.)
1 failed
~~~

## Why

In src/common/consts.py, columns transposes each row tile on pe into bank 7 and copies it out on dve. The added fifth column, for vrow3, waits for cst_v at 6, the increment of the fourth copy, which fills vc5. With that wait removed, worker 1 raised PsumBankConflict: nothing ordered the pe write of bank 7 and that dve read. The changed kernel, with the wait, passed. The runs do not isolate the padding, the 64-row tail or the exchanges.

It was wrong to hold that, without the cst_p gate, nothing stood between the vrow3 memset and its loads: with the gate emptied the run passed, so another order held, which the runs do not isolate.

In columns, bank 7 held while each later transpose waited for the preceding copy's cst_v increment, and failed when the last one lost that wait.

Read before the verdict: src/common/consts.py:20-92, src/common/stream.py:1-70, src/layout.py:1-75, src/gpt2xl/plan.py:7-86, src/common/own.py:1-80, src/schedule.py:36-114.
